# Will this change to a Trainium2 kernel pass its check?

The kernel runs 3 model parts in a row (mamba780, stable3, mt5d) on the 8 cores of one Trainium2 chip. It is written with Tile and Bass and kept as a source tree under src/, which a build step joins into one file. The check builds it, runs it in the instruction-level simulator with the race detector on, and compares the outputs with a reference. The source before the change passes.

## The change

~~~diff
--- a/src/common/exchange.py
+++ b/src/common/exchange.py
@@ -4,20 +4,24 @@
     def __init__(self, k, stack, shapes):
         inbox, outbox = k.arena.frame("inbox"), k.fixed
         self.k = k
-        self.got = {n: inbox.tile("in_" + n, [s[0], CORES, *s[1:]], d) for n, (s, d) in shapes.items()}
-        self.mine = {n: outbox.tile("out_" + n, list(s), d) for n, (s, d) in shapes.items()}
+        self.mine = {n: outbox.tile("out_" + n, list(s), d) for n, (s, d, _) in shapes.items()}
+        self.got = {n: inbox.tile("in_" + n, list(s) if trade else [s[0], CORES, *s[1:]], d) for n, (s, d, trade) in shapes.items()}
         self.cc = stack.enter_context(k.tc.collective(replica_groups=GROUP, shared_outs=[t[:] for t in self.got.values()], sems=len(shapes) + 1))
         *sems, self.local = self.cc.sems
         self.sem = dict(zip(shapes, sems))
         self.sent = 0
-    def gather(self, name):
+    def _send(self, name, **pattern):
         mine, got = self.mine[name], self.got[name]
-        free = " ".join("abcd"[: len(mine.shape) - 1])
-        n = self.cc.remote_dma_broadcast_einops(got[:], mine[:], remote_sem=self.sem[name], local_sem=self.local,
-                                                repeat=f"R p {free} -> S p R {free}")
+        n = self.cc.remote_dma_broadcast_einops(got[:], mine[:], remote_sem=self.sem[name], local_sem=self.local, **pattern)
         self.sent += self.k.nc.gpsimd.remote_dma_broadcast_local_sem_inc
         self.cc.wait_inc(self.sem[name], n, acquire=[got[:]])
         return got
+    def gather(self, name):
+        free = " ".join("abcd"[: len(self.mine[name].shape) - 1])
+        return self._send(name, repeat=f"R p {free} -> S p R {free}")
+    def trade(self, name):
+        free = " ".join("abcd"[: len(self.mine[name].shape) - 2])
+        return self._send(name, rearrange=f"R p S {free} -> S p R {free}")
     def finish(self):
         self.cc.wait_inc(self.local, self.sent, acquire_for_writing=[t[:] for t in self.mine.values()], block_collective=True)
 
--- a/src/common/kern.py
+++ b/src/common/kern.py
@@ -1,9 +1,11 @@
 from src.common.arena import Arena
+from src.common.stream import Stream
 class Kern:
     def __init__(self, tc, ins, outs, stack):
         self.tc, self.nc, self.ins, self.outs = tc, tc.nc, ins, outs
         self.arena = Arena(tc, stack)
         self.pid = tc.nc.partition_id()
+        self.stream = Stream(self)
         self.fixed = self.arena.frame("fixed")
     def bank(self, number, name, shape, dtype):
         return self.arena.bank(number, name, shape, dtype)
--- /dev/null
+++ b/src/common/stream.py
@@ -0,0 +1,14 @@
+from concourse import mybir
+WAIT = mybir.DependencyInfo(mybir.DependencyClass.Sync, mybir.DependencyReason.DATA)
+class Stream:
+    def __init__(self, k):
+        self.k, self.gate = k, None
+    def load(self, dst, src):
+        ins = self.k.nc.sync.dma_start(out=dst, in_=src)
+        if self.gate is not None:
+            self.k.tc.add_manual_dep(ins.ins, self.gate.ins.name, WAIT, reason="the stream pauses for an exchange")
+            self.gate = None
+        return ins
+    def hold(self, ins):
+        self.gate = ins
+
--- a/src/main.py
+++ b/src/main.py
@@ -2,12 +2,13 @@
 from src.common.kern import Kern
 from src.schedule import run
 ALL = ("core_a", "core_b", "hbm")
-BY_COLUMN = ("mamba780_w_z", "mamba780_w_dt", "mamba780_w_o", "stable3_w_q", "stable3_w_k", "stable3_w_v", "mt5d_w_gate", "mt5d_w_up")
+BY_COLUMN = ("mamba780_w_z", "mamba780_w_dt", "stable3_w_q", "stable3_w_k", "stable3_w_v", "mt5d_w_gate", "mt5d_w_up")
 BY_ENTRY = ("mamba780_dt_bias", "mamba780_a_log", "mamba780_skip", "mamba780_g_o")
 BY_HEAD = ("stable3_k_past", "stable3_v_past")
 def input_shard_spec():
     spec = {name: (None, ALL) for name in BY_COLUMN}
     spec |= {name: (ALL,) for name in BY_ENTRY}
+    spec["mamba780_w_o"] = (ALL, None)
     return spec | {name: (None, ALL, None, None) for name in BY_HEAD}
 def tile_stack_mamba780_stable3_mt5d_kernel(tc, ins, outs):
     with ExitStack() as stack:
--- a/src/mamba780/config.py
+++ b/src/mamba780/config.py
@@ -12,5 +12,6 @@
 EPS = 1e-5
 COLS = D // 8
 CUT = 64
+MIX = COLS // 2 + 1
 MSG = COLS // 2 + 4
 
--- a/src/mamba780/conv.py
+++ b/src/mamba780/conv.py
@@ -1,6 +1,6 @@
 from src.common.pe import chain
 from src.common.types import F4, FN, OP, P
-from src.mamba780.config import T, TAPS
+from src.mamba780.config import NCH, T, TAPS
 def silu2(k, out, x, th):
     k.nc.scalar.activation(th, x, FN.Tanh, scale=0.5)
     k.nc.vector.scalar_tensor_tensor(out, th, 1.0, x, OP.add, OP.mult)
@@ -12,4 +12,6 @@
     silu2(k, m.uS[:, part, :], ps[:], m.th[:, part, :])
 def gate(k, m):
     silu2(k, m.zS[:], m.z[:], m.zth[:])
+    for i in range(NCH):
+        k.nc.gpsimd.tensor_scalar(m.zG[:, i, :], m.zS[:, i, :], m.g_o_col[:, i : i + 1], None, OP.mult)
 
--- a/src/mamba780/load.py
+++ b/src/mamba780/load.py
@@ -3,15 +3,15 @@
 from src.common.types import BF, P
 from src.mamba780.config import KT, NCH, NU, OWN, TAPS, WIDE
 def load_x(k, m):
-    k.nc.sync.dma_start(out=m.x[:], in_=k.ins["mamba780_x"][:, :])
+    k.stream.load(m.x[:], k.ins["mamba780_x"][:, :])
 def load_weights(k, m):
-    nc, ins = k.nc, k.ins
-    nc.sync.dma_start(out=m.w_dt[:], in_=ins["mamba780_w_dt"].rearrange("(p j) n -> p j n", j=KT))
+    load, ins = k.stream.load, k.ins
+    load(m.w_dt[:], ins["mamba780_w_dt"].rearrange("(p j) n -> p j n", j=KT))
     wu = ins["mamba780_w_u"].rearrange("(p j) n -> p j n", j=KT)
-    nc.sync.dma_start(out=m.w_u[:, :, OWN:], in_=wu[:, :, WIDE:])
-    nc.sync.dma_start(out=m.w_u[:, :, 0:OWN], in_=wu[:, :, bass.ds(k.pid * OWN, OWN)])
-    nc.sync.dma_start(out=m.w_z[:], in_=ins["mamba780_w_z"].rearrange("(p j) n -> p j n", j=KT))
-    nc.sync.dma_start(out=m.w_o[:], in_=ins["mamba780_w_o"].rearrange("(c p) n -> p c n", p=P))
+    load(m.w_u[:, :, OWN:], wu[:, :, WIDE:])
+    load(m.w_u[:, :, 0:OWN], wu[:, :, bass.ds(k.pid * OWN, OWN)])
+    load(m.w_z[:], ins["mamba780_w_z"].rearrange("(p j) n -> p j n", j=KT))
+    load(m.w_o[:], ins["mamba780_w_o"].rearrange("(c p) n -> p c n", p=P))
 def load_small(k, m):
     act, ins, w = k.nc.scalar, k.ins, m.work
     m.g_a = w.tile("g_a", [P, KT], BF)
@@ -21,7 +21,7 @@
     m.taps = w.tile("taps", [TAPS, NU * P], BF)
     act.dma_start(out=m.taps[:, OWN:], in_=ins["mamba780_taps"][:, WIDE:])
     act.dma_start(out=m.taps[:, 0:OWN], in_=ins["mamba780_taps"][:, bass.ds(k.pid * OWN, OWN)])
-    m.skip = row_to_all(k, w, "skip", ins["mamba780_skip"], BF, queue=act)
+    m.skip = row_to_all(k, w, "skip", ins["mamba780_skip"], BF)
     m.g_o = w.tile("g_o", [NCH, P], BF)
-    act.dma_start(out=m.g_o[:], in_=ins["mamba780_g_o"].rearrange("(c p) -> c p", p=P))
+    k.nc.gpsimd.dma_start(out=m.g_o[:], in_=ins["mamba780_g_o"].rearrange("(c p) -> c p", p=P))
 
--- a/src/mamba780/mix.py
+++ b/src/mamba780/mix.py
@@ -1,6 +1,6 @@
 from src.common.pe import chain, flip
-from src.common.types import BF, F4, FN, OP, P
-from src.mamba780.config import HE, NCH, OWN, OWN_HEADS, T
+from src.common.types import BF, CORES, F4, FN, OP, P
+from src.mamba780.config import COLS, HE, NCH, OWN_HEADS, T
 def link(k, m):
     ps = k.bank(1, "link_ps", [P, T], F4)
     k.nc.tensor.matmul(ps[:], lhsT=m.uS[:, NCH, :], rhs=m.uS[:, NCH + 1, :], start=True, stop=True)
@@ -13,21 +13,24 @@
     m.val = m.work.tile("val", [T, OWN_HEADS, HE], BF)
     k.nc.vector.tensor_tensor(m.val[:], vt[:].rearrange("t c (b e) -> t (c b) e", e=HE), m.dt_half[:].unsqueeze(2).to_broadcast([T, OWN_HEADS, HE]), OP.mult)
 def mix(k, m, msg):
-    nc, w = k.nc, m.work
+    nc = k.nc
     pm = k.bank(2, "mix_ps", [P, NCH, T], F4)
     for i in range(NCH):
         for b in range(2):
             h = 2 * i + b
             nc.tensor.matmul(pm[b * HE : (b + 1) * HE, i, :], lhsT=m.val[:, h, :], rhs=m.faded[:, h, :], start=True, stop=False)
         nc.tensor.matmul(pm[:, i, :], lhsT=m.diag_skip[:, i, :], rhs=m.uS[:, i, :], start=False, stop=True)
-    mix_bf = w.tile("mix_bf", [P, NCH, T], BF)
-    nc.vector.scalar_tensor_tensor(mix_bf[:], pm[:], 0.5, m.zS[:], OP.mult, OP.mult)
-    sq = w.tile("mix_sq", [P, NCH, T], BF)
-    nc.scalar.activation(sq[:], mix_bf[:], FN.Square)
+    nc.vector.scalar_tensor_tensor(m.mixG[:], pm[:], 0.5, m.zG[:], OP.mult, OP.mult)
+    nc.vector.scalar_tensor_tensor(m.mix[:], pm[:], 0.5, m.zS[:], OP.mult, OP.mult)
+    sq = m.work.tile("mix_sq", [P, NCH, T], BF)
+    nc.scalar.activation(sq[:], m.mix[:], FN.Square)
+    for g in range(4):
+        ps = k.bank((0, 1, 5, 7)[g], f"part_ps{g}", [T, 2, COLS], F4)
+        cols = slice(2 * g * COLS, (2 * g + 2) * COLS)
+        chain(nc, ps[:].rearrange("t a n -> t (a n)"), ((m.mixG[:, i, :], m.w_o[:, i, cols]) for i in range(NCH)))
+        out = msg[:, 2 * g : 2 * g + 2, 0 : COLS // 2].bitcast(BF)
+        (nc.scalar.copy if g % 2 else nc.vector.tensor_copy)(out, ps[:])
     ss = k.bank(3, "mix_ss", [T, 1], F4)
     chain(nc, ss[:], ((sq[:, i, :], k.consts.ones[:, 0:1]) for i in range(NCH)))
-    out = msg[:, 0 : OWN // 2].bitcast(BF).rearrange("p (c t) -> p c t", t=T)
-    for i in range(NCH):
-        nc.vector.tensor_scalar(out[:, i, :], mix_bf[:, i, :], m.g_o_col[:, i : i + 1], None, OP.mult)
-    nc.vector.tensor_copy(msg[:, OWN // 2 :], ss[:])
+    nc.vector.tensor_copy(msg[:, :, COLS // 2], ss[:].to_broadcast([T, CORES]))
 
--- a/src/mamba780/out.py
+++ b/src/mamba780/out.py
@@ -2,15 +2,14 @@
 from src.common.norms import rsqrt_mean
 from src.common.pe import chain
 from src.common.types import AX, BF, CORES, F4, FN, OP
-from src.mamba780.config import COLS, CUT, EPS, NCH, OWN, T, WIDE
-def out(k, m, every, msg):
+from src.mamba780.config import COLS, CUT, EPS, T, WIDE
+def out(k, m, got, msg):
     nc, w = k.nc, m.work
     ss = w.tile("mix_total", [T, 1], F4)
-    nc.vector.tensor_reduce(ss[:], every[:, :, OWN // 2 :].rearrange("p r one -> p (r one)"), AX.X, OP.add)
+    first = nc.vector.tensor_reduce(ss[:], got[:, :, COLS // 2], AX.X, OP.add)
     rstd = rsqrt_mean(k, w, "mix", ss[:], WIDE, EPS)
     py = k.bank(2, "y0_ps", [T, COLS], F4)
-    blocks = [(r, i) for r in range(CORES) for i in range(NCH)]
-    chain(nc, py[:], ((every[:, r, i * T // 2 : (i + 1) * T // 2].bitcast(BF), m.w_o[:, b, :]) for b, (r, i) in enumerate(blocks)))
+    chain(nc, py[:], ((k.consts.ident[:], got[:, r, 0 : COLS // 2].bitcast(BF)) for r in range(CORES)))
     y = msg[:, 0 : COLS // 2].bitcast(BF)
     junk = w.tile("y0_junk", [T, COLS], BF)
     for i, (at, n) in enumerate(((0, CUT), (CUT, COLS - CUT))):
@@ -18,4 +17,5 @@
         nc.vector.scalar_tensor_tensor(y[:, part], py[:, part], rstd[:], m.x[:, bass.ds(k.pid * COLS + at, n)], OP.mult, OP.add,
                                        accum_out=msg[:, COLS // 2 + i : COLS // 2 + i + 1])
         nc.scalar.activation(junk[:, part], y[:, part], FN.Square, accum_out=msg[:, COLS // 2 + 2 + i : COLS // 2 + 3 + i])
+    return first
 
--- a/src/mamba780/plan.py
+++ b/src/mamba780/plan.py
@@ -1,5 +1,5 @@
 from src.common.types import BF, F4, P
-from src.mamba780.config import COLS, D, KT, NCH, NU, OWN, OWN_HEADS, T, TAPS, WIDE
+from src.mamba780.config import D, KT, NCH, NU, OWN, OWN_HEADS, T, TAPS
 class Mamba:
     pass
 def plan(k):
@@ -16,10 +16,13 @@
     m.th = f.tile("conv_th", [P, NU, T], F4)
     m.zth = f.tile("gate_th", [P, NCH, T], F4)
     m.x = b.tile("x", [T, D], BF)
-    m.w_o = b.tile("w_o", [P, WIDE // P, COLS], BF)
+    m.w_o = b.tile("w_o", [P, NCH, D], BF)
     m.uS = b.tile("uS", [P, NU, T], BF)
     m.zS = b.tile("zS", [P, NCH, T], F4)
     m.fade = b.tile("fade", [P, OWN_HEADS, T], BF)
+    m.zG = b.tile("zG", [P, NCH, T], F4)
+    m.mix = b.tile("mix_bf", [P, NCH, T], BF)
+    m.mixG = b.tile("mix_g", [P, NCH, T], BF)
     m.faded = b.tile("faded", [P, OWN_HEADS, T], BF)
     m.diag_skip = b.tile("diag_skip", [P, NCH, P], BF)
     return m
--- a/src/mamba780/project.py
+++ b/src/mamba780/project.py
@@ -10,8 +10,9 @@
         chain(k.nc, ps[:, n, :], ((m.w_u[:, j, i * P : (i + 1) * P], m.hT[:, j, :]) for j in range(KT)))
     part = slice(blocks[0], blocks[-1] + 1)
     copy(m.uT[:, part, TAPS - 1 :], ps[:])
-def project_z(k, m):
-    m.z = k.bank(6, "z_ps", [P, NCH, T], F4)
-    for i in range(NCH):
+def project_z(k, m, blocks):
+    if 0 in blocks:
+        m.z = k.bank(6, "z_ps", [P, NCH, T], F4)
+    for i in blocks:
         chain(k.nc, m.z[:, i, :], ((m.w_z[:, j, i * P : (i + 1) * P], m.hT[:, j, :]) for j in range(KT)))
 
--- a/src/mt5d/load.py
+++ b/src/mt5d/load.py
@@ -7,10 +7,9 @@
     for i, name in enumerate(("g_a", "g_c", "g_m")):
         k.nc.gpsimd.dma_start(out=d.gains[i * NK : (i + 1) * NK, :], in_=k.ins["mt5d_" + name].rearrange("(j p) -> j p", p=P))
 def load_weights(k, d, parts):
-    nc, ins = k.nc, k.ins
     heads = bass.ds(d.mine * P, P)
     def rows(tile, name, cols=slice(None)):
-        nc.sync.dma_start(out=tile[:], in_=ins["mt5d_" + name].rearrange("(j p) n -> p j n", p=P)[:, :, cols])
+        k.stream.load(tile[:], k.ins["mt5d_" + name].rearrange("(j p) n -> p j n", p=P)[:, :, cols])
     for tile, name in parts:
         rows(tile, name, heads if tile.shape[2] == P else slice(None))
 def gain_columns(k, d):
--- a/src/schedule.py
+++ b/src/schedule.py
@@ -1,7 +1,7 @@
 from src.common.consts import Consts
 from src.common.exchange import Exchange
 from src.common.tables import LOGS, TANH, switch
-from src.common.types import BF, ENG, F4, P
+from src.common.types import BF, CORES, ENG, F4, P
 from src.mamba780 import config as mc
 from src.mamba780 import conv, decay, mix, norm, out, project, small
 from src.mamba780 import load as m_load
@@ -18,47 +18,47 @@
 from src.stable3 import plan as s_plan
 from src.stable3 import project as s_project
 MESSAGES = {
-    "mix": ((mc.T, mc.OWN // 2 + 1), F4),
-    "y0": ((mc.T, mc.MSG), F4),
-    "heads": ((sc.E, sc.OWN_HEADS, sc.B), BF),
-    "y1a": ((P, sc.B), BF),
-    "y1r": ((sc.B, sc.COLS_R), BF),
-    "self": ((P, dc.B), BF),
-    "cross": ((P, dc.B), BF),
-    "hidden": ((P, dc.NH * dc.B), BF),
-    "y2": ((dc.B, P), BF),
+    "mix": ((mc.T, CORES, mc.MIX), F4, True),
+    "y0": ((mc.T, mc.MSG), F4, False),
+    "heads": ((sc.E, sc.OWN_HEADS, sc.B), BF, False),
+    "y1a": ((P, sc.B), BF, False),
+    "y1r": ((sc.B, sc.COLS_R), BF, False),
+    "self": ((P, dc.B), BF, False),
+    "cross": ((P, dc.B), BF, False),
+    "hidden": ((P, dc.NH * dc.B), BF, False),
+    "y2": ((dc.B, P), BF, False),
 }
 def run(k, stack):
     k.x = x = Exchange(k, stack, MESSAGES)
     stack.enter_context(k.tc.manual_schedule(engines={ENG.PE, ENG.DVE, ENG.Activation, ENG.SP}))
     m, s = m_plan(k), s_plan.plan(k)
+    switch(k, LOGS)
     m_load.load_x(k, m)
     m_load.load_small(k, m)
-    switch(k, LOGS)
     m_load.load_weights(k, m)
-    s_load.load_weights(k, s)
+    s_load.load_weights(k, s, 0)
     k.consts = Consts(k)
     decay.triangles(k, m)
     s_load.load_small(k, s)
+    fold.gains(k, s)
     mamba(k, m, x)
-    s_plan.plan_cache(k, s)
-    s_load.load_keys(k, s)
     fold.bias(k, s, 0)
     fold.fold(k, s, 0)
-    out.out(k, m, x.got["mix"], x.mine["y0"])
+    k.stream.hold(out.out(k, m, x.got["mix"], x.mine["y0"]))
+    s_load.load_weights(k, s, 1)
     y0 = x.gather("y0")
+    s_plan.plan_cache(k, s)
     s_plan.plan_vals(k, s, 5)
-    s_load.load_vals(k, s, 0)
     fold.bias(k, s, 1)
     fold.fold(k, s, 1)
     stable(k, s, x, y0)
     decoder(k, s, x)
     x.finish()
 def mamba(k, m, x):
+    norm.norm(k, m)
+    project.project_dt(k, m)
     small.columns(k, m)
-    norm.norm(k, m)
     small.diagonals(k, m)
-    project.project_dt(k, m)
     decay.steps(k, m)
     k.nc.vector.memset(m.uT[:, :, 0 : mc.TAPS - 1], 0.0)
     project.project_u(k, m, (3, 4), 1, k.nc.scalar.copy)
@@ -66,32 +66,37 @@
     conv.conv(k, m, (3, 4), 3)
     mix.link(k, m)
     project.project_u(k, m, (0, 1, 2), 2, k.nc.vector.tensor_copy)
+    project.project_z(k, m, (0,))
     conv.conv(k, m, (0, 1, 2), 4)
-    project.project_z(k, m)
+    project.project_z(k, m, (1, 2))
+    conv.gate(k, m)
     mix.values(k, m)
-    conv.gate(k, m)
     switch(k, LOGS)
     mix.mix(k, m, x.mine["mix"])
-    x.gather("mix")
+    x.trade("mix")
 def stable(k, s, x, y0):
-    fold.bias(k, s, 2)
-    fold.fold(k, s, 2)
     s_norm.weights(k, s)
     soft.masks(k, s)
     scores.prepare(k, s)
-    keys.turn_keys(k, s, range(0, 12))
-    s_norm.norm(k, s, y0)
+    k.stream.hold(s_norm.norm(k, s, y0))
+    s_load.load_weights(k, s, 2)
+    s_load.load_keys(k, s)
+    s_load.load_vals(k, s, 0)
     s_norm.rows(k, s, y0)
     s_project.project(k, s, 0)
     s_project.rotate(k, s, 0)
     s_project.project(k, s, 1)
     scores.queries(k, s)
-    s_project.project(k, s, 2)
+    fold.bias(k, s, 2)
+    fold.fold(k, s, 2)
     s_project.rotate(k, s, 1)
     s_project.new_scores(k, s)
+    keys.turn_keys(k, s, range(0, scores.PER))
+    s_project.project(k, s, 2)
     s_plan.plan_late(k, s)
     for g in range(scores.BANKS):
-        keys.turn_keys(k, s, range(max(12, g * scores.PER), (g + 1) * scores.PER))
+        if g:
+            keys.turn_keys(k, s, range(g * scores.PER, (g + 1) * scores.PER), (6, 7, 3, 4))
         scores.scores(k, s, g)
     s_plan.plan_vals(k, s, 3)
     s_load.load_vals(k, s, 5)
--- a/src/stable3/fold.py
+++ b/src/stable3/fold.py
@@ -1,5 +1,5 @@
 from src.common.pe import chain
-from src.common.types import F4, OP, P
+from src.common.types import F4, FN, OP, P
 from src.stable3.config import B, NA, NB, OWN
 def blocks(s, i):
     return [s.wA[:, i, j, :] for j in range(NA)] + [s.wB[:, i, j, :] for j in range(NB)]
@@ -8,10 +8,14 @@
     every = blocks(s, i) + [s.wC[:, i, j, :] for j in range(NA)]
     chain(k.nc, ps[:], ((s.bias[:, c : c + 1].to_broadcast([P, B]), w) for c, w in enumerate(every)))
     k.nc.scalar.copy(s.bw[:, i, :], ps[:])
+def gains(k, s):
+    s.gain_f = k.fixed.tile("s_gain_f", [P, NA + NB + NA], F4)
+    k.nc.gpsimd.tensor_copy(s.gain_f[:], s.gain[:])
 def fold(k, s, i):
+    nc, gain = k.nc, s.gain_f
     for c, w in enumerate(blocks(s, i)):
-        k.nc.vector.tensor_scalar(w, w, s.gain[:, c : c + 1], None, OP.mult)
+        nc.scalar.activation(w, w, FN.Copy, scale=gain[:, c : c + 1])
         if c < NA:
             at = NA + NB + c
-            k.nc.vector.scalar_tensor_tensor(w, s.wC[:, i, c, :], s.gain[:, at : at + 1], w, OP.mult, OP.add)
+            nc.vector.scalar_tensor_tensor(w, s.wC[:, i, c, :], gain[:, at : at + 1], w, OP.mult, OP.add)
 
--- a/src/stable3/keys.py
+++ b/src/stable3/keys.py
@@ -4,9 +4,9 @@
 PER = KEY_CHUNK // 2
 def turned(s, i):
     return s.keys[i // PER][:].rearrange("p (a c n) -> p a c n", a=PER, c=BLOCKS)[:, i % PER, :, :]
-def turn_keys(k, s, pairs):
+def turn_keys(k, s, pairs, banks=(6, 7)):
     for i in pairs:
-        ps = k.bank(6 + i % 2, f"kT_ps{i}", [P, BLOCKS, P], BF)
+        ps = k.bank(banks[i % len(banks)], f"kT_ps{i}", [P, BLOCKS, P], BF)
         pair = turned(s, i)
         for c in range(BLOCKS):
             flip(k, ps[:, c, :], pair[:, c, :])
--- a/src/stable3/load.py
+++ b/src/stable3/load.py
@@ -15,25 +15,23 @@
     s.bias, s.gain = cols
     s.cos = row_to_all(k, f, "cos", ins["stable3_cos"][0, :], BF, rows=B)
     s.sin = row_to_all(k, f, "sin", ins["stable3_sin"][0, :], BF, rows=B)
-def load_weights(k, s):
-    nc, ins = k.nc, k.ins
-    for i, name in enumerate("qkv"):
-        w = ins["stable3_w_" + name]
-        nc.sync.dma_start(out=s.wA[:, i, :, :], in_=w[0:START_B, :].rearrange("(p s) n -> p s n", s=NA))
-        nc.sync.dma_start(out=s.wB[:, i, :, :], in_=w[START_B:START_C, :].rearrange("(p s) n -> p s n", s=NB))
-        nc.sync.dma_start(out=s.wC[:, i, :, :], in_=w[START_C:D, :].rearrange("(p s) n -> p s n", s=NA))
+def load_weights(k, s, i):
+    w = k.ins["stable3_w_" + "qkv"[i]]
+    k.stream.load(s.wA[:, i, :, :], w[0:START_B, :].rearrange("(p s) n -> p s n", s=NA))
+    k.stream.load(s.wB[:, i, :, :], w[START_B:START_C, :].rearrange("(p s) n -> p s n", s=NB))
+    k.stream.load(s.wC[:, i, :, :], w[START_C:D, :].rearrange("(p s) n -> p s n", s=NA))
 def load_keys(k, s):
     src = k.ins["stable3_k_past"].rearrange("b h (sh sl) e -> (h sh) b (sl e)", sl=SLO)
     for i, t in enumerate(s.keys):
         b = i * KEY_CHUNK
-        k.nc.sync.dma_start(out=t[:].rearrange("p (b n) -> p b n", b=KEY_CHUNK), in_=src[:, b : b + KEY_CHUNK, :])
+        k.stream.load(t[:].rearrange("p (b n) -> p b n", b=KEY_CHUNK), src[:, b : b + KEY_CHUNK, :])
 def load_vals(k, s, first):
     src = k.ins["stable3_v_past"].rearrange("(g a) h (sh sl) e -> (a h sh) g (sl e)", a=TWO, sl=VLO)
     for i in range(first, len(s.vals)):
         t, g = s.vals[i], i * VAL_CHUNK
-        k.nc.sync.dma_start(out=t[:, 0 : VAL_CHUNK * VLO * E].rearrange("p (g n) -> p g n", g=VAL_CHUNK), in_=src[:, g : g + VAL_CHUNK, :])
+        k.stream.load(t[:, 0 : VAL_CHUNK * VLO * E].rearrange("p (g n) -> p g n", g=VAL_CHUNK), src[:, g : g + VAL_CHUNK, :])
 def load_out(k, s, which):
     w = k.ins["stable3_w_o"].rearrange("(h e) n -> e h n", e=E)
     first, n, at = {"a": (k.pid * COLS_A, COLS_A, 0), "r": (k.pid * COLS_R + START_R, COLS_R, COLS_A)}[which]
-    k.nc.sync.dma_start(out=s.w_o[:, :, at : at + n], in_=w[:, :, bass.ds(first, n)])
+    k.stream.load(s.w_o[:, :, at : at + n], w[:, :, bass.ds(first, n)])
 
--- a/src/stable3/norm.py
+++ b/src/stable3/norm.py
@@ -12,7 +12,7 @@
     nc, w = k.nc, s.work
     sums = y0[:, :, COLS // 2 :].rearrange("t r (c a) -> t r c a", a=2)
     part = w.tile("s_parts", [T, CORES, 2, 2], F4)
-    nc.vector.tensor_tensor(part[:], sums, s.counts[:], OP.mult)
+    first = nc.vector.tensor_tensor(part[:], sums, s.counts[:], OP.mult)
     mean = w.tile("s_mean", [T, 2], F4)
     nc.vector.tensor_reduce(mean[:], part[:].rearrange("t r c a -> t c r a"), AX.XY, OP.add)
     sq = w.tile("s_sq", [T, 1], F4)
@@ -29,6 +29,7 @@
         for i in range(4):
             flip(k, ps[:, i, :], split[4 * g + i])
         (nc.scalar.copy if g == 1 else nc.vector.tensor_copy)(s.xT[:, 4 * g : 4 * g + 4, :], ps[:, :, FIRST:])
+    return first
 def rows(k, s, y0):
     nc = k.nc
     rows = y0[:, :, 0 : COLS // 2].bitcast(BF)
--- a/src/stable3/plan.py
+++ b/src/stable3/plan.py
@@ -29,7 +29,7 @@
         s.vals.append(s.val_frame.tile(f"vals{i}", [P, VAL_CHUNK * VLO * E + pad], BF))
 def plan_late(k, s):
     late = k.arena.frame("proj")
-    s.late = late
+    s.late, s.tail = late, k.arena.frame("keys", skip=57 * 1024)
     s.s_sb = late.tile("s_sb", [P, PAIRS, UNITS * OWN_HEADS], F4)
     s.p = late.tile("p_diag", [P, TWO * OWN_HEADS, VLO, G], BF)
     s.w_o = k.arena.frame("proj", skip=17920).tile("s_w_o", [E, HEADS, COLS_A + COLS_R], BF)
--- a/src/stable3/scores.py
+++ b/src/stable3/scores.py
@@ -32,13 +32,13 @@
             u0, n = todo[mine[0]][1], len(mine)
             nc.tensor.matmul(ps[:, j, u0 * OWN_HEADS : (u0 + n) * OWN_HEADS], lhsT=kT[:, c, :],
                              rhs=s.q[:, mine[0] : mine[0] + n, :, i], start=False, stop=j == PER - 1 and c == BLOCKS - 1)
-    half = PER // 2
-    nc.vector.tensor_copy(s.s_sb[:, g * PER : g * PER + half, :], ps[:, 0:half, :])
-    nc.scalar.copy(s.s_sb[:, g * PER + half : (g + 1) * PER, :], ps[:, half:, :])
+    (nc.scalar.copy if g == 1 else nc.vector.tensor_copy)(s.s_sb[:, g * PER : (g + 1) * PER, :], ps[:])
 def by_sequence(k, s):
-    s.t = k.bank(2, "t_ps", [B, OWN_HEADS, SLO, SHI], F4)
+    s.t = []
     cols = s.s_sb[:].rearrange("p a (x l h) -> p (a x) l h", l=SLO, h=OWN_HEADS)
     for h in range(OWN_HEADS):
+        ps = k.bank((2, 3, 4, 6)[h], f"t_ps{h}", [B, SLO, P], F4)
         for sl in range(SLO):
-            k.nc.tensor.matmul(s.t[:, h, sl, :], lhsT=cols[:, :, sl, h], rhs=k.consts.ident_f[:, h * SHI : (h + 1) * SHI], start=True, stop=True)
+            k.nc.tensor.transpose(ps[:, sl, :], cols[:, :, sl, h], k.consts.ident_f[:])
+        s.t.append(ps[:, :, h * SHI : (h + 1) * SHI])
 
--- a/src/stable3/soft.py
+++ b/src/stable3/soft.py
@@ -5,27 +5,21 @@
 def soft(k, s):
     nc, w = k.nc, s.late
     col = [B, OWN_HEADS]
-    top = w.tile("s_top", col, F4)
-    nc.vector.tensor_reduce(top[:], s.t[:].rearrange("b h l x -> b h (l x)"), AX.X, OP.max)
-    nc.vector.tensor_tensor(top[:], top[:], s.s_new[:], OP.max)
-    low = w.tile("s_low", col, F4)
-    nc.vector.tensor_scalar(low[:], top[:], -SCALE, None, OP.mult)
-    gap = w.tile("s_gap", col, F4)
+    top, low, gap, total, fresh, inv = (w.tile("s_" + n, col, F4) for n in ("top", "low", "gap", "sum", "fresh", "inv"))
+    prob = w.tile("s_prob", [B, OWN_HEADS, SLO, SHI], F4)
+    for h in range(OWN_HEADS):
+        one = slice(h, h + 1)
+        nc.vector.tensor_reduce(top[:, one], s.t[h], AX.XY, OP.max)
+        nc.vector.tensor_tensor(top[:, one], top[:, one], s.s_new[:, one], OP.max)
+        nc.vector.tensor_scalar(low[:, one], top[:, one], -SCALE, None, OP.mult)
+        nc.scalar.activation(prob[:, h, :, :], s.t[h], FN.Exp, bias=low[:, one], scale=SCALE, accum_out=total[:, one])
     nc.vector.tensor_tensor(gap[:], s.s_new[:], top[:], OP.subtract)
-    prob = w.tile("s_prob", [B, OWN_HEADS, SLO * SHI], F4)
-    total = w.tile("s_sum", col, F4)
-    for h in range(OWN_HEADS):
-        nc.scalar.activation(prob[:, h, :], s.t[:, h, :, :].rearrange("b l x -> b (l x)"), FN.Exp, bias=low[:, h : h + 1], scale=SCALE, accum_out=total[:, h : h + 1])
-    fresh = w.tile("s_fresh", col, F4)
     nc.scalar.activation(fresh[:], gap[:], FN.Exp, scale=SCALE)
     nc.vector.tensor_tensor(total[:], total[:], fresh[:], OP.add)
-    inv = w.tile("s_inv", col, F4)
     nc.vector.reciprocal(inv[:], total[:])
-    s.fresh = w.tile("s_fresh_normed", col, F4)
-    nc.vector.tensor_tensor(s.fresh[:], fresh[:], inv[:], OP.mult)
     normed = w.tile("s_normed", [B, VLO, OWN_HEADS, VHI], BF)
     for h in range(OWN_HEADS):
-        src = prob[:, h, :].rearrange("b (l v two) -> b two l v", l=SLO, two=2)
+        src = prob[:, h, :, :].rearrange("b l (v two) -> b two l v", two=2)
         dst = normed[:, :, h, :].rearrange("b (two l) v -> b two l v", two=2)
         if h % 2:
             nc.scalar.activation(dst, src, FN.Copy, scale=inv[:, h : h + 1])
@@ -35,13 +29,12 @@
     for a in range(TWO):
         for sl in range(VLO):
             flip(k, ps[a * 64 : a * 64 + 64, sl, :, :].rearrange("p g a -> p (g a)"), normed[:, sl, :, :].rearrange("b h x -> b (h x)"))
+    s.fresh = w.tile("s_fresh_normed", col, F4)
+    nc.vector.tensor_tensor(s.fresh[:], fresh[:], inv[:], OP.mult)
+    pT = s.tail.tile("pT", [P, TWO, VLO, G], BF)
+    nc.vector.tensor_copy(pT[:].rearrange("p a l g -> p l g a"), ps[:])
     for n in range(TWO * OWN_HEADS):
-        a = n // OWN_HEADS
-        mask = s.p_mask[:, n : n + 1]
-        if n % 2:
-            nc.scalar.activation(s.p[:, n, :, :], ps[:, :, :, a], FN.Copy, scale=mask)
-        else:
-            nc.vector.tensor_scalar(s.p[:, n, :, :], ps[:, :, :, a], mask, None, OP.mult)
+        nc.vector.tensor_scalar(s.p[:, n, :, :], pT[:, n // OWN_HEADS, :, :], s.p_mask[:, n : n + 1], None, OP.mult)
 def masks(k, s):
     s.p_mask = k.fixed.tile("p_mask", [P, TWO * OWN_HEADS], F4)
     t = s.p_mask[:]
--- a/src/stable3/values.py
+++ b/src/stable3/values.py
@@ -1,7 +1,7 @@
 from src.common.types import BF, F4, OP, P
 from src.stable3.config import B, E, G, OWN_HEADS, TWO, VAL_CHUNK, VLO
 def new_values(k, s):
-    s.v_new = s.late.tile("v_new", [B, OWN_HEADS, P], BF)
+    s.v_new = s.tail.tile("v_new", [B, OWN_HEADS, P], BF)
     k.nc.gpsimd.memset(s.v_new[:], 0.0)
     k.nc.vector.tensor_tensor(s.v_new[:, :, 0:E], s.qkv[:, 2, :, :], s.fresh[:].unsqueeze(2).to_broadcast([B, OWN_HEADS, E]), OP.mult)
 def pads(k, s):
~~~

## Review

The change moves stream loads, adds a trade exchange and a manual dependency, and places new tiles. The question here is how src/common/arena.py places frames and banks.

~~~text
$ cat -n src/common/arena.py | sed -n '1,80p'
1	from math import prod
2	from src.common.types import SIZE
3	KB = 1024
4	BANK = 2 * KB
5	SIZES = {"keys": 60 * KB, "vals": 60 * KB + 128, "proj": 37 * KB + 512, "inbox": 28 * KB, "fixed": 22 * KB}
6	LIMIT = 212_800
7	REGIONS = {name: sum(list(SIZES.values())[:i]) for i, name in enumerate(SIZES)}
8	assert sum(SIZES.values()) <= LIMIT
9	class Frame:
10	    def __init__(self, arena, region, skip=0):
11	        self.arena, self.region = arena, region
12	        self.base, self.size = REGIONS[region], SIZES[region]
13	        self.top = skip
14	    def tile(self, name, shape, dtype):
15	        at = self.top
16	        self.top += -(-prod(shape[1:]) * SIZE[dtype] // 32) * 32
17	        assert self.top <= self.size, f"region {self.region}: {name} ends at {self.top} of {self.size}"
18	        return self.arena.sbuf.tile(shape, dtype, name=name, offset=self.base + at)
19	class Arena:
20	    def __init__(self, tc, stack):
21	        self.sbuf = stack.enter_context(tc.sbuf_pool(name="arena", bufs=1))
22	        self.psum = stack.enter_context(tc.psum_pool(name="banks", bufs=1))
23	    def frame(self, region, skip=0):
24	        return Frame(self, region, skip)
25	    def bank(self, number, name, shape, dtype):
26	        return self.psum.tile(shape, dtype, name=name, offset=number * BANK)
~~~

src/common/arena.py lines 5 to 18 fix five regions and assert that frames stay inside them; two frames on one region start at their skip. This part asks which stages follow in src/schedule.py from line 76, and which loads they use.

~~~text
$ cat -n src/schedule.py | sed -n '76,155p'
76	def stable(k, s, x, y0):
77	    fold.bias(k, s, 2)
78	    fold.fold(k, s, 2)
79	    s_norm.weights(k, s)
80	    soft.masks(k, s)
81	    scores.prepare(k, s)
82	    keys.turn_keys(k, s, range(0, 12))
83	    s_norm.norm(k, s, y0)
84	    s_norm.rows(k, s, y0)
85	    s_project.project(k, s, 0)
86	    s_project.rotate(k, s, 0)
87	    s_project.project(k, s, 1)
88	    scores.queries(k, s)
89	    s_project.project(k, s, 2)
90	    s_project.rotate(k, s, 1)
91	    s_project.new_scores(k, s)
92	    s_plan.plan_late(k, s)
93	    for g in range(scores.BANKS):
94	        keys.turn_keys(k, s, range(max(12, g * scores.PER), (g + 1) * scores.PER))
95	        scores.scores(k, s, g)
96	    s_plan.plan_vals(k, s, 3)
97	    s_load.load_vals(k, s, 5)
98	    s_load.load_out(k, s, "a")
99	    scores.by_sequence(k, s)
100	    soft.soft(k, s)
101	    values.new_values(k, s)
102	    values.pads(k, s)
103	    values.values(k, s, x.mine["heads"][:])
104	def decoder(k, s, x):
105	    d = d_plan.plan(k)
106	    d_load.load_small(k, d)
107	    d_load.load_weights(k, d, ((d.w_q, "w_q"), (d.w_k, "w_k"), (d.w_v, "w_v"), (d.mem, "mem"), (d.w_ck, "w_ck"), (d.w_cv, "w_cv")))
108	    d_load.load_weights(k, d, ((d.w_o, "w_o"), (d.w_cq, "w_cq"), (d.w_co, "w_co")))
109	    s_load.load_out(k, s, "r")
110	    d_load.load_weights(k, d, ((d.w_gate, "w_gate"), (d.w_up, "w_up"), (d.w_down, "w_down")))
111	    heads = x.gather("heads")
112	    d_plan.plan_work(k, d)
113	    attend.mask(k, d)
114	    d_load.gain_columns(k, d)
115	    s_out.out_a(k, s, heads, x.mine["y1a"])
116	    y1 = x.gather("y1a")
117	    d_load.fold(k, d, 0, (d.w_q, d.w_k, d.w_v))
118	    x0 = y1[:, 0 : dc.NK, :]
119	    attend.self_attend(k, d, x0, x.mine["self"])
120	    mixed = x.gather("self")
121	    memory.turn(k, d)
122	    memory.keys(k, d)
123	    d_load.fold(k, d, 1, (d.w_cq,))
124	    x1, x1b = attend.project_back(k, d, "a", mixed, d.w_o, x0)
125	    memory.values(k, d)
126	    attend.cross_attend(k, d, x1, x1b, x.mine["cross"])
127	    mixed = x.gather("cross")
128	    d_load.fold(k, d, 2, (d.w_gate, d.w_up))
129	    x2, x2b = attend.project_back(k, d, "c", mixed, d.w_co, x1)
130	    ffn.hidden(k, d, x2, x2b, x.mine["hidden"], lambda: switch(k, TANH))
131	    every = x.gather("hidden")
132	    s_out.out_r(k, s, heads, x.mine["y1r"])
133	    s_out.rows_a(k, d.work, y1)
134	    ffn.down(k, d, every, x.mine["y2"])
135	    y2 = x.gather("y2")
136	    s_out.rows_r(k, x.gather("y1r"))
137	    ffn.store(k, y2)
~~~

In src/common/arena.py several frames may be opened on one region. This part asks where src/stable3/plan.py places the weights, the caches, the work tiles and the late tiles.

~~~text
$ cat -n src/stable3/plan.py | sed -n '1,50p'
1	from src.common.types import BF, F4, P
2	from src.mamba780.config import T
3	from src.stable3.config import B, COLS_A, COLS_R, D, E, G, HEADS, KEY_CHUNK, NA, NB, OWN, OWN_HEADS, PAD, PAIRS, SLO, TWO, UNITS, VAL_CHUNK, VLO
4	EARLY = 44_416
5	class Stable:
6	    pass
7	def plan(k):
8	    s = Stable()
9	    proj, early = k.arena.frame("proj"), k.arena.frame("vals", skip=EARLY)
10	    s.work = early
11	    s.wA = proj.tile("wA", [P, 3, NA, OWN], BF)
12	    s.wB = proj.tile("wB", [P, 3, NB, OWN], BF)
13	    s.wC = proj.tile("wC", [P, 3, NA, OWN], BF)
14	    s.bw = k.fixed.tile("s_bw", [B, 3, OWN], F4)
15	    s.x = k.fixed.tile("s_x", [T, D], BF)
16	    s.xn = early.tile("s_xn", [T, D - 1024], BF)
17	    s.xT = early.tile("s_xT", [P, NA + NB, B], BF)
18	    s.qkv = k.fixed.tile("s_qkv", [B, 3, OWN_HEADS, E], F4)
19	    s.q_pad = early.tile("q_pad", [B, OWN_HEADS, PAD + E + PAD], BF)
20	    s.zero = early.tile("zero_q", [P, 512], BF)
21	    return s
22	def plan_cache(k, s):
23	    keys, s.val_frame = k.arena.frame("keys"), k.arena.frame("vals")
24	    s.keys = [keys.tile(f"keys{i}", [P, KEY_CHUNK * SLO * E], BF) for i in range(B // KEY_CHUNK)]
25	    s.vals = []
26	def plan_vals(k, s, n):
27	    for i in range(len(s.vals), len(s.vals) + n):
28	        pad = 64 if i == G // VAL_CHUNK - 1 else 0
29	        s.vals.append(s.val_frame.tile(f"vals{i}", [P, VAL_CHUNK * VLO * E + pad], BF))
30	def plan_late(k, s):
31	    late = k.arena.frame("proj")
32	    s.late = late
33	    s.s_sb = late.tile("s_sb", [P, PAIRS, UNITS * OWN_HEADS], F4)
34	    s.p = late.tile("p_diag", [P, TWO * OWN_HEADS, VLO, G], BF)
35	    s.w_o = k.arena.frame("proj", skip=17920).tile("s_w_o", [E, HEADS, COLS_A + COLS_R], BF)
~~~

The sizes of the stable3 tiles need the dimensions of that stage. This part asks for the constants in src/stable3/config.py.

~~~text
$ grep -rnE = src/stable3/config.py
1:B = 96
2:FIRST = 32
3:D = 2560
4:HEADS, OWN_HEADS, E = 32, 4, 80
5:OWN = OWN_HEADS * E
6:PAST = 128
7:SCALE = 0.111803399
8:EPS = 1e-6
9:TURN = 10
10:NA, NB = 8, 4
11:START_B, START_C = 1024, 1536
12:SHI, SLO = 32, 4
13:PAIRS = B // 2
14:BLOCKS = 5
15:UNITS = 2 * SLO
16:PAD = 128
17:VHI, VLO, TWO = 16, 8, 2
18:G = B // TWO
19:COLS_A, COLS_R, START_R = 128, 192, 1024
20:KEY_CHUNK, VAL_CHUNK = 12, 6
~~~

Open hazards: overlap of keys 7 with the new tail tiles, the PSUM banks, the gate on the SP queue. The score banks and the pair count per bank are not yet printed. This part asks in src/stable3/scores.py which bank each score group takes, against the new turn banks 6, 7, 3, 4 and the banks 2, 3, 4, 6 of the sequence tiles.

~~~text
$ cat -n src/stable3/scores.py | sed -n '1,60p'
1	from src.common.pe import flip
2	from src.common.types import BF, F4, P
3	from src.stable3.config import B, BLOCKS, E, OWN_HEADS, PAD, PAIRS, SHI, SLO, UNITS
4	from src.stable3.keys import turned
5	BANKS = 3
6	PER = PAIRS // BANKS
7	def windows():
8	    return [(c, u, PAD + P * c - E * u) for c in range(BLOCKS) for u in range(UNITS) if E * u < P * (c + 1) and E * (u + 1) > P * c]
9	def prepare(k, s):
10	    k.nc.gpsimd.memset(s.q_pad[:], 0.0)
11	    k.nc.gpsimd.memset(s.zero[:], 0.0)
12	def queries(k, s):
13	    nc = k.nc
14	    nc.vector.tensor_copy(s.q_pad[:, :, PAD : PAD + E], s.qkv[:, 0, :, :])
15	    todo = windows()
16	    s.q = s.work.tile("q_win", [P, len(todo), OWN_HEADS, PAIRS], BF)
17	    for i, (_, u, at) in enumerate(todo):
18	        ps = k.bank(3 + i % 2, f"q_ps{i}", [P, OWN_HEADS, PAIRS, 2], BF)
19	        for h in range(OWN_HEADS):
20	            flip(k, ps[:, h, :, :].rearrange("p a b -> p (a b)"), s.q_pad[:, h, at : at + P])
21	        (nc.vector.tensor_copy if i % 2 else nc.scalar.copy)(s.q[:, i, :, :], ps[:, :, :, u // SLO])
22	def scores(k, s, g):
23	    nc = k.nc
24	    todo = windows()
25	    ps = k.bank((5, 0, 1)[g], f"s_ps{g}", [P, PER, UNITS * OWN_HEADS], F4)
26	    nc.tensor.matmul(ps[:].rearrange("p a c -> p (a c)"), lhsT=k.consts.ident[:], rhs=s.zero[:], start=True, stop=False)
27	    for j in range(PER):
28	        i = g * PER + j
29	        kT = turned(s, i)
30	        for c in range(BLOCKS):
31	            mine = [n for n, t in enumerate(todo) if t[0] == c]
32	            u0, n = todo[mine[0]][1], len(mine)
33	            nc.tensor.matmul(ps[:, j, u0 * OWN_HEADS : (u0 + n) * OWN_HEADS], lhsT=kT[:, c, :],
34	                             rhs=s.q[:, mine[0] : mine[0] + n, :, i], start=False, stop=j == PER - 1 and c == BLOCKS - 1)
35	    half = PER // 2
36	    nc.vector.tensor_copy(s.s_sb[:, g * PER : g * PER + half, :], ps[:, 0:half, :])
37	    nc.scalar.copy(s.s_sb[:, g * PER + half : (g + 1) * PER, :], ps[:, half:, :])
38	def by_sequence(k, s):
39	    s.t = k.bank(2, "t_ps", [B, OWN_HEADS, SLO, SHI], F4)
40	    cols = s.s_sb[:].rearrange("p a (x l h) -> p (a x) l h", l=SLO, h=OWN_HEADS)
41	    for h in range(OWN_HEADS):
42	        for sl in range(SLO):
43	            k.nc.tensor.matmul(s.t[:, h, sl, :], lhsT=cols[:, :, sl, h], rhs=k.consts.ident_f[:, h * SHI : (h + 1) * SHI], start=True, stop=True)
~~~

Score banks are 5, 0 and 1 (line 25), q banks 3 and 4 (line 18), so the turn banks 6, 7, 3, 4 do not name a score bank. Where does the library define the broadcast helper and its local increment?

~~~text
$ grep -rnE 'def remote_dma_broadcast|remote_dma_broadcast_local_sem_inc|def add_manual_dep|def wait_inc|class DependencyClass|class DependencyReason|def collective|def manual_schedule' lib/concourse
(library or docs, not printed)
~~~

The list gave bass.py line 811 for the broadcast helper. This part asks how it maps rearrange and repeat onto senders and receivers.

~~~text
$ cat -n lib/concourse/bass.py | sed -n '811,890p'
(library or docs, not printed)
~~~

The new stream file uses add_manual_dep, which the list placed in tile_rust.pyi at line 675. The question is what that stub says of cross-engine dependencies.

~~~text
$ cat -n lib/concourse/tile_rust.pyi | sed -n '660,700p'
(library or docs, not printed)
~~~

The stub says that, apart from some exceptions it lists, a Sync dependency makes the load wait until the named instruction finishes, and src/schedule.py issues both gates earlier. Release of overlapping tiles decides whether a late reader meets a bad read or a cycle. The question is what docs say about tiles at explicit offsets.

~~~text
$ grep -rnE 'offset=|overlap|add_manual_dep|DependencyClass|DependencyReason|manual_schedule|fp32 transpose|is_transpose' docs
(library or docs, not printed)
~~~

The page list pointed to 02-tile.md line 48 for tiles at offsets. Which accesses does Tile order there?

~~~text
$ cat -n docs/trainium-docs/programming-models/02-tile.md | sed -n '46,72p'
(library or docs, not printed)
~~~

Docs state that a first write waits for the last use of tiles written earlier on its bytes. The bias and gain folding of weights 2 moves behind scores.queries. This part asks which bank fold.bias takes, since a live qkv_ps or q_ps tile in the same bank would block PE.

~~~text
$ cat -n src/stable3/fold.py | sed -n '1,20p'
1	from src.common.pe import chain
2	from src.common.types import F4, OP, P
3	from src.stable3.config import B, NA, NB, OWN
4	def blocks(s, i):
5	    return [s.wA[:, i, j, :] for j in range(NA)] + [s.wB[:, i, j, :] for j in range(NB)]
6	def bias(k, s, i):
7	    ps = k.bank(3 + i % 2, f"s_bw_ps{i}", [B, OWN], F4)
8	    every = blocks(s, i) + [s.wC[:, i, j, :] for j in range(NA)]
9	    chain(k.nc, ps[:], ((s.bias[:, c : c + 1].to_broadcast([P, B]), w) for c, w in enumerate(every)))
10	    k.nc.scalar.copy(s.bw[:, i, :], ps[:])
11	def fold(k, s, i):
12	    for c, w in enumerate(blocks(s, i)):
13	        k.nc.vector.tensor_scalar(w, w, s.gain[:, c : c + 1], None, OP.mult)
14	        if c < NA:
15	            at = NA + NB + c
16	            k.nc.vector.scalar_tensor_tensor(w, s.wC[:, i, c, :], s.gain[:, at : at + 1], w, OP.mult, OP.add)
~~~

fold.bias 2 takes bank 3 (line 7) after the q readers, and project 2 stands after it. The order project 2 after rotate 1 and new_scores is new. This part asks in src/stable3/project.py what each of these stages reads of s.qkv, s.bw and the norm results.

~~~text
$ cat -n src/stable3/project.py | sed -n '1,40p'
1	from src.common.pe import chain
2	from src.common.types import AX, F4, OP
3	from src.stable3.config import B, E, OWN, OWN_HEADS, TURN
4	from src.stable3.fold import blocks
5	def project(k, s, i):
6	    ps = k.bank(1 + i % 2, f"qkv_ps{i}", [B, OWN], F4)
7	    chain(k.nc, ps[:], ((s.xT[:, c, :], wt) for c, wt in enumerate(blocks(s, i))))
8	    k.nc.vector.tensor_tensor(s.qkv[:, i, :, :].rearrange("b h e -> b (h e)"), ps[:], s.bw[:, i, :], OP.add)
9	def rotate(k, s, i):
10	    nc, w = k.nc, s.work
11	    x = s.qkv[:, i, :, :]
12	    lo, hi = x[:, :, 0:TURN], x[:, :, TURN : 2 * TURN]
13	    n = [B, OWN_HEADS, TURN]
14	    cos, sin = (t[:].unsqueeze(1).to_broadcast(n) for t in (s.cos, s.sin))
15	    part = [w.tile(f"turn{i}{j}", n, F4) for j in range(4)]
16	    for t, a, b in zip(part, (lo, hi, hi, lo), (cos, sin, cos, sin)):
17	        nc.vector.tensor_tensor(t[:], a, b, OP.mult)
18	    nc.vector.tensor_tensor(lo, part[0][:], part[1][:], OP.subtract)
19	    nc.vector.tensor_tensor(hi, part[2][:], part[3][:], OP.add)
20	def new_scores(k, s):
21	    nc, w = k.nc, s.work
22	    prod = w.tile("s_prod", [B, OWN_HEADS, E], F4)
23	    nc.vector.tensor_tensor(prod[:], s.qkv[:, 0, :, :], s.qkv[:, 1, :, :], OP.mult)
24	    s.s_new = w.tile("s_new", [B, OWN_HEADS], F4)
25	    nc.vector.tensor_reduce(s.s_new[:], prod[:], AX.X, OP.add)
~~~

The meaning of the pattern letters stays open. The lines read for tiles, banks, the gates and the stage order show no cycle. Does the check of the changed kernel agree with that?

## Verdict

1. The change swaps the mix gather for a trade of partial products, gates SP loads, reorders stages, moves v_new near the end of the keys region, and places the new tile pT there.
2. Memory: pT takes 1536 and v_new 1024 bytes from 58368, ending at 60928 of 61440. Keys tile 7 lies there. The 02-tile.md page, line 48, makes a first write wait for the last use of tiles written earlier; the keys are last read in the score groups, before soft. The late tiles end at 15584, below s_w_o at 17920.
3. Banks: turns use 6, 7, 3, 4; scores use 5, 0, 1 (scores.py line 25). fold.bias 2 uses bank 3 after the q readers, and project 2 uses bank 1 before score group 2. No reader follows a new owner in these lines.
4. Gates: weights 1 wait for the first instruction of out, weights 2 for the first of the norm. Neither instruction needs a load behind its gate; fold 2 now stands behind the norm. Hence no cycle.
5. Open: the R and S letters of the trade and its increment. The trade weighs most. It likely sends block S of each core to core S, matching the sum in out.py. Likely result: passes.

Forecast: passes.

## The check

~~~text
tile_stack_mamba780_stable3_mt5d.py: 41 modules, 1140 lines
Relative error of output 0 in the simulator: 4.136e-03
Relative error of output 1 in the simulator: 5.132e-03
Relative error of output 2 in the simulator: 7.882e-03
1 passed
~~~

## What the pass rests on

The check passed with errors of 4.1e-03, 5.1e-03 and 7.9e-03, so the verdict held, though the trade letters were never read in the library. Two sets of tiles meet in the late stage: key tiles past their last reader and live value tiles. Does the build fail when the new tail frame stands on the value tiles instead?

The change puts pT and v_new on the last bytes of the keys region, where the last key tile has had its last reader in the score groups. With the frame in the vals region, pT lies at 58368 to 59904 inside value tile 7, which spans 53760 to 61568. Its first write then waits for the last use of that value tile, a matmul in values, which reads s.p, which soft builds from pT. The waits form a cycle that Tile's scheduler should refuse at the build.

~~~diff
--- a/src/stable3/plan.py
+++ b/src/stable3/plan.py
@@ -29,7 +29,7 @@
         s.vals.append(s.val_frame.tile(f"vals{i}", [P, VAL_CHUNK * VLO * E + pad], BF))
 def plan_late(k, s):
     late = k.arena.frame("proj")
-    s.late, s.tail = late, k.arena.frame("keys", skip=57 * 1024)
+    s.late, s.tail = late, k.arena.frame("vals", skip=57 * 1024)
     s.s_sb = late.tile("s_sb", [P, PAIRS, UNITS * OWN_HEADS], F4)
     s.p = late.tile("p_diag", [P, TWO * OWN_HEADS, VLO, G], BF)
     s.w_o = k.arena.frame("proj", skip=17920).tile("s_w_o", [E, HEADS, COLS_A + COLS_R], BF)
~~~

Likely a deadlock at the build: the first write of pT should wait for a tile slot held by vals7, whose last reader in values needs pT through s.p, so no core should start.

~~~text
tile_stack_mamba780_stable3_mt5d.py: 41 modules, 1140 lines
E   concourse.bass_interp.DeadlockException: Deadlock detected!
E   Tile a_mask_1981 (needed by I-1982, InstMemset from src/mt5d/attend.py:27) is waiting for a slot of tag 'offset=61440 bytes=384 bufs=1 align_bytes=32' of pool 'arena' (bufs=1); live tiles on the bytes of that tag's free slots: vals0_583.
E   Tile v_new_1549 (needed by I-1550, InstMemset from src/stable3/values.py:5) is waiting for a slot of tag 'offset=121344 bytes=1024 bufs=1 align_bytes=32' of pool 'arena' (bufs=1); live tiles on the bytes of that tag's free slots: vals7_1463.
E   Tile pT_1539 (needed by I-1540, InstTensorCopy from src/stable3/soft.py:35) is waiting for a slot of tag 'offset=119808 bytes=1536 bufs=1 align_bytes=32' of pool 'arena' (bufs=1); live tiles on the bytes of that tag's free slots: vals7_1463.
E   If tiles on the same bytes must be live at the same time, give one of them other bytes, for example with offset= or a larger ring window.
Core 0 deadlocked waiting for tile slot a_mask_1981 (space=SB, bytes=49152, tag=Some("offset=61440 bytes=384 bufs=1 align_bytes=32_arena_95")) in I-1982
Core 0 deadlocked waiting for tile slot v_new_1549 (space=SB, bytes=131072, tag=Some("offset=121344 bytes=1024 bufs=1 align_bytes=32_arena_95")) in I-1550
Core 0 deadlocked waiting for tile slot pT_1539 (space=SB, bytes=196608, tag=Some("offset=119808 bytes=1536 bufs=1 align_bytes=32_arena_95")) in I-1540
(cores stuck: [0]; every core's waits and its program are in check.log)
1 failed
~~~

## Why

The changed kernel passed. src/stable3/plan.py opens its tail frame at byte 58368 of the keys region, and pT and v_new lie there on bytes of the last key tile. src/schedule.py issues the turning and scoring of the keys before soft, so those readers need neither tile. The try moved the frame to the vals region, and Tile's scheduler refused the build: pT and v_new waited for bytes on which vals7 was live. The matmuls in values that read vals7 also read s.p, which soft computes from pT, so pT's wait could not end. The runs do not isolate the trade, the load gates, the PSUM banks or the moved folds. In these runs pT held on bytes whose earlier readers did not depend on it, and failed on bytes whose remaining readers did.

Read before the verdict: src/common/arena.py:1-80, src/schedule.py:76-155, src/stable3/plan.py:1-50, src/stable3/scores.py:1-60, lib/concourse/bass.py:811-890, lib/concourse/tile_rust.pyi:660-700, docs/trainium-docs/programming-models/02-tile.md:46-72, src/stable3/fold.py:1-20, src/stable3/project.py:1-40.
